# Will this change to a Trainium2 kernel pass its check?

The kernel runs 3 model parts in a row (sdxl, openelm, qwen317) on the 8 cores of one Trainium2 chip. It is written with Tile and Bass and kept as a source tree under src/, which a build step joins into one file. The check builds it, runs it in the instruction-level simulator with the race detector on, and compares the outputs with a reference. The source before the change passes.

## The change

~~~diff
--- a/src/common/consts.py
+++ b/src/common/consts.py
@@ -1,23 +1,27 @@
 from src.common.arena import F32, BF16
 from src.common.kernel import Alu
-VECTORS = {}
-ROWS = 0
-for _name, _n in (("sdxl_g_a", 10), ("sdxl_b_a", 10), ("sdxl_g_c", 10), ("sdxl_b_c", 10), ("sdxl_g_m", 10), ("sdxl_b_m", 10),
-                  ("sdxl_b_gate", 5), ("sdxl_b_up", 5), ("openelm_g_a", 12), ("openelm_g_m", 12), ("qwen317_g_m", 16)):
-    VECTORS[_name] = (ROWS, _n)
-    ROWS += _n
+GROUPS = ((("sdxl_g_a", 10), ("sdxl_b_a", 10)),
+          (("sdxl_g_c", 10), ("sdxl_b_c", 10), ("sdxl_g_m", 10), ("sdxl_b_m", 10), ("sdxl_b_gate", 5), ("sdxl_b_up", 5),
+           ("openelm_g_a", 12), ("openelm_g_m", 12), ("qwen317_g_m", 16)))
+VECTORS, ROWS = {}, [0, 0]
+for _g, _names in enumerate(GROUPS):
+    for _name, _n in _names:
+        VECTORS[_name] = (_g, ROWS[_g], _n)
+        ROWS[_g] += _n
 REGIONS = [
     ("ident", 130048, [128, 128], BF16, "setup", "end"),
     ("pair2", 130560, [128, 128], F32, "setup", "end"),
     ("pair4", 131072, [128, 128], F32, "setup", "end"),
-    ("vecs", 131584, [128, 128], F32, "s_self", "end"),
-    ("vstage", 132096, [128, 128], BF16, "setup", "s_self"),
+    ("vecs0", 131584, [128, 20], F32, "s_self", "s_self"),
+    ("vecs1", 131680, [128, 90], F32, "s_rows", "end"),
+    ("vstage0", 132096, [128, 128], BF16, "setup", "s_self"),
+    ("vstage1", 206720, [128, 128], BF16, "setup", "s_rows"),
     ("epsc", 211904, [128, 2], F32, "setup", "end"),
     ("identf", 211968, [128, 128], F32, "setup", "end"),
 ]
 def make(k):
     t, pool = k.t, k.pool
-    identf, pair2, pair4 = t["identf"], t["pair2"], t["pair4"]
+    identf = t["identf"]
     k.eps = {}
     for i, e in enumerate((1e-5, 1e-6)):
         k.eps[e] = t["epsc"][:, i:i + 1]
@@ -38,23 +42,25 @@
     pool.tensor_copy(t["permE"][:, :].rearrange("p (q m t) -> p q m t", q=4, m=2), identf[:, :].rearrange("p (m q t) -> p q m t", m=2, q=4))
     pool.memset(t["permQ"][:, :], 0.0)
     pool.tensor_copy(t["permQ"][:, :].rearrange("p (q m t) -> p q m t", q=4, m=2)[:, :, 0], identf[:, 0:64].rearrange("p (q t) -> p q t", q=4))
-def small_loads(k):
-    out = []
-    for name, (row, n) in VECTORS.items():
+def small_loads(k, group):
+    out, stage = [], k.t[f"vstage{group}"]
+    for name, (g, row, n) in VECTORS.items():
+        if g != group:
+            continue
         src = k.ins[name].rearrange("(k p) -> k p", p=128)
         if name.startswith("openelm"):
             src = k.ins[name].rearrange("(q j p) -> j q p", p=128, j=3)
-        out.append((k.t["vstage"], k.t["vstage"][row:row + n, :], src))
+        out.append((stage, stage[row:row + n, :], src))
     return out
-def turn_vectors(s):
-    t, n = s.k.t, ROWS
-    ps = s.k.pair[3][:, 1, :].bitcast(BF16)
-    m = s.pe.did(s.pe.eng.transpose(ps[:, 0:n], t["vstage"][0:n, :], t["ident"][0:n, 0:n]))
+def turn_vectors(s, group, bank):
+    t, n = s.k.t, ROWS[group]
+    ps = bank.bitcast(BF16)
+    m = s.pe.did(s.pe.eng.transpose(ps[:, 0:n], t[f"vstage{group}"][0:n, :], t["ident"][0:n, 0:n]))
     def copy():
         s.dve.wait(s.pe, m)
-        return s.dve.did(s.dve.eng.tensor_copy(t["vecs"][:, 0:n], ps[:, 0:n]))
+        return s.dve.did(s.dve.eng.tensor_copy(t[f"vecs{group}"][:, 0:n], ps[:, 0:n]))
     return copy
 def vec(k, name, i=0, n=1):
-    row, _ = VECTORS[name]
-    return k.t["vecs"][:, row + i:row + i + n]
+    group, row, _ = VECTORS[name]
+    return k.t[f"vecs{group}"][:, row + i:row + i + n]
 
--- a/src/common/setup.py
+++ b/src/common/setup.py
@@ -1,21 +1,23 @@
 import concourse.bass as bass
 from src.common import consts
-def small_loads(k):
+def own_rows(k):
     t, ins, pid = k.t, k.ins, k.pid
-    out = consts.small_loads(k)
-    own = lambda ap, pattern, **n: ap.rearrange(pattern, **n)[bass.ds(pid, 1)]
+    out = []
     for c in range(2):
         for h in range(2):
             p0 = 64 * c + 32 * h
             out.append((t["xr"], t["xr"][p0:p0 + 32, :], ins["sdxl_x"][bass.ds(pid * 32 + 256 * h, 32), 640 * c:640 * c + 640]))
-        for i, n in enumerate(("sdxl_b_o", "sdxl_b_co", "sdxl_b_down")):
+    for i, n in enumerate(("sdxl_b_o", "sdxl_b_co", "sdxl_b_down")):
+        for c in range(2):
             out.append((t["bias3"], t["bias3"][64 * c:64 * c + 64, i, :], ins[n][640 * c:640 * c + 640].unsqueeze(0).broadcast_to([64, 640])))
     return out
+def burst(k, name, eng, loads):
+    sem = k.tc.alloc_semaphore(name)
+    tensors = {id(t): t for t, _, _ in loads}
+    with k.tc.tile_critical(name=name, done={(sem, 16 * len(loads)): [t[:] for t in tensors.values()]}):
+        for _, part, source in loads:
+            eng.dma_start(out=part, in_=source).then_inc(sem, 16)
 def load(k, more):
-    loads = small_loads(k) + more
-    sem = k.tc.alloc_semaphore("small")
-    tensors = {id(t): t for t, _, _ in loads}
-    with k.tc.tile_critical(name="small", done={(sem, 16 * len(loads)): [t[:] for t in tensors.values()]}):
-        for _, part, source in loads:
-            k.act.dma_start(out=part, in_=source).then_inc(sem, 16)
+    burst(k, "small_act", k.act, consts.small_loads(k, 0))
+    burst(k, "small_pool", k.pool, own_rows(k) + consts.small_loads(k, 1) + more)
 
--- a/src/common/stream.py
+++ b/src/common/stream.py
@@ -5,11 +5,11 @@
     def __init__(self, k, loads):
         self.k, self.loads, self.i = k, loads, 0
         self.sems = [k.tc.alloc_semaphore(f"stream{i}") for i in range(RING)]
-    def go(self, *steps, hold=None):
+    def go(self, *steps, hold=()):
         k, done, counts = self.k, {}, [0] * RING
         with k.tc.tile_critical(name="stream_" + steps[0], done=done):
-            if hold is not None:
-                k.sp.keepalive_nop([k.sp.lower_ap(k.t[hold][:])])
+            for name in hold:
+                k.sp.keepalive_nop([k.sp.lower_ap(k.t[name][:])])
             for step in steps:
                 for tensor, part, source in self.loads[step]:
                     r = self.i % RING
@@ -19,6 +19,5 @@
                     counts[r] += 16
                     done.setdefault((self.sems[r], counts[r]), []).append(tensor[:])
                     self.i += 1
-            if hold is not None:
-                done[self.sems[r], counts[r]].append(k.t[hold][:])
+            done[self.sems[r], counts[r]].extend(k.t[name][:] for name in hold)
 
--- a/src/main.py
+++ b/src/main.py
@@ -5,7 +5,6 @@
 from src.openelm import attn as e_attn, ffn as e_ffn, hand_over, loads as e_loads, plan as e_plan, qkv as e_qkv, tables
 from src.qwen317 import ffn as q_ffn, intake as q_intake, loads as q_loads, plan as q_plan
 from src.sdxl import attn, cross_kv, ffn, intake, ln1, loads as s_loads, plan as s_plan, rows
-from src.common.exchange import all_gather
 STEPS = ["setup", "s_self", "s_ckv", "s_mix", "s_rows", "s_ag", "s_ffn", "s_rs", "e_in", "e_kv", "e_attn", "e_ag", "e_ffn", "e_rs",
          "q_in", "q_ag", "q_ffn", "q_rs", "q_sum", "end"]
 ALL8, FOUR = ("core_a", "core_b", "hbm"), ("core_a", "core_b")
@@ -26,29 +25,33 @@
     setup.load(k, tables.small_loads(k))
     consts.make(k)
     k.pool.memset(t["mixS"][:], 0.0)
+    intake.run(k)
+    consts.make_more(k)
+    tables.make(k)
     with section(k, "self") as s:
         attn.run(s, ln1.run(s))
     attn.exchange(k)
-    intake.run(k)
-    consts.make_more(k)
-    tables.make(k)
     cross_kv.run(k)
     cross_kv.exchange(k)
-    stream.go("wcq", "wco", "up", hold="mixR")
+    stream.go("wcq", "wco", "gate", hold=["mixR", "ckR", "cvR"])
     rows.run(k)
-    all_gather(k, [(t["h3R"][:], t["h3S"][:].rearrange("p k n -> p (k n)"))])
-    stream.go("down", "e_qkv", "e_wo", hold="h3R")
+    ffn.gather(k)
+    stream.go("up", "down", "e_qkv", "e_wo", hold=["h3R"])
     ffn.run(k)
     ffn.exchange(k)
     hand_over.run(k)
     e_qkv.exchange(k)
     hand_over.copy_out(k)
-    stream.go("e_up", "e_down", hold="kvR")
+    stream.go("e_up", "e_down", hold=["kvR", "y0R"])
     e_attn.run(k)
+    e_ffn.gather(k)
+    stream.go("q_up", "q_down", hold=["e_hR"])
     e_ffn.run(k)
-    stream.go("q_up", "q_down", hold="e_rsR")
+    e_ffn.exchange(k)
     q_intake.run(k)
+    q_ffn.gather(k)
     q_ffn.run(k)
+    q_ffn.exchange(k)
     q_intake.copy_out(k)
     q_ffn.finish(k)
 
--- a/src/openelm/attn.py
+++ b/src/openelm/attn.py
@@ -60,5 +60,5 @@
         s.ready(s.dve, d, t["e_hS"])
         s.finished(s.pe, *(t[x] for x in ("e_qT", "kvR", "ident", "identf", "pair4", "e_mask", "e_v", "e_P", "e_PT", "e_mT", "e_wo", "resid", "e_xn", "ste")), *k.pair)
         s.finished(s.act, *(t[x] for x in ("e_P", "e_PT", "e_mT", "e_xn", "ste", "epsc")), *k.pair)
-        s.finished(s.dve, *(t[x] for x in ("e_v", "e_P", "e_xn", "ste", "vecs", "resid")), *k.pair)
+        s.finished(s.dve, *(t[x] for x in ("e_v", "e_P", "e_xn", "ste", "vecs1", "resid")), *k.pair)
 
--- a/src/openelm/ffn.py
+++ b/src/openelm/ffn.py
@@ -41,7 +41,6 @@
         s.ready(dve, dve.n, src)
 def run(k):
     t = k.t
-    all_gather(k, [(t["e_hR"][:], t["e_hS"][:].rearrange("p k n -> p (k n)"))])
     with section(k, "openelm_ffn") as s:
         s.act.eng.preload_act_table(Act.Silu)
         banks = Banks(s)
@@ -49,6 +48,11 @@
         s.finished(s.pe, t["e_hR"], t["e_wg"], t["e_wu"], t["e_wdn"], t["e_hid"])
         s.finished(s.act, t["e_sil"], *k.pair)
         s.finished(s.dve, t["e_sil"], t["e_hid"], *k.pair)
+def gather(k):
+    t = k.t
+    all_gather(k, [(t["e_hR"][:], t["e_hS"][:].rearrange("p k n -> p (k n)"))])
+def exchange(k):
+    t = k.t
     scatter_sums(k, t["e_rsR"], [t["e_rsS0"], t["e_rsS1"]], 4)
 def finish(s):
     t, pe, dve = s.k.t, s.pe, s.dve
--- a/src/openelm/hand_over.py
+++ b/src/openelm/hand_over.py
@@ -15,7 +15,7 @@
         qkv.turn(s, qkv.rotate(s, n))
         s.finished(s.pe, *(t[x] for x in ("rsR", "identf", "ident", "permS", "pair4", "resid", "y0", "e_hT", "e_wqkv", "e_rot", "e_xn", "ste")), *k.pair)
         s.finished(s.act, *(t[x] for x in ("e_xn", "ste", "epsc", "e_q5")), *k.pair)
-        s.finished(s.dve, *(t[x] for x in ("e_xn", "ste", "vecs", "e_hT", "resid", "e_q5", "e_rot", "e_sq", "e_tmp", "e_tab", "e_qT")), *k.pair)
+        s.finished(s.dve, *(t[x] for x in ("e_xn", "ste", "vecs1", "e_hT", "resid", "e_q5", "e_rot", "e_sq", "e_tmp", "e_tab", "e_qT")), *k.pair)
         s.finished(s.pool, *(t[x] for x in ("e_q5", "e_tmp", "e_tab")))
 def copy_out(k):
     t = k.t
--- a/src/qwen317/ffn.py
+++ b/src/qwen317/ffn.py
@@ -51,15 +51,19 @@
         lane, out = (dve, act)[n % 2], t[f"q_rsS{n}"]
         lane.wait(pe, c)
         s.ready(lane, lane.did(lane.eng.tensor_copy(out[:], ps) if lane is dve else lane.eng.copy(out[:], ps)), out)
+def gather(k):
+    t = k.t
+    all_gather(k, [(t["q_hR"][:], t["q_hS"][:].rearrange("p a n -> p (a n)"))])
 def run(k):
     t = k.t
-    all_gather(k, [(t["q_hR"][:], t["q_hS"][:].rearrange("p a n -> p (a n)"))])
     with section(k, "qwen_ffn") as s:
         s.act.eng.preload_act_table(Act.Silu)
         down(s, up(s, gains(s)))
         s.finished(s.pe, t["q_hT"], t["q_wg"], t["q_wu"], t["q_hn"], t["q_hid"], t["q_wdn"], t["ident"])
-        s.finished(s.act, t["q_hR"], t["q_hT"], t["vecs"], t["q_sil"], *k.pair)
-        s.finished(s.dve, t["q_hR"], t["q_hT"], t["vecs"], t["q_sil"], t["q_hn"], t["q_hid"], *k.pair)
+        s.finished(s.act, t["q_hR"], t["q_hT"], t["vecs1"], t["q_sil"], *k.pair)
+        s.finished(s.dve, t["q_hR"], t["q_hT"], t["vecs1"], t["q_sil"], t["q_hn"], t["q_hid"], *k.pair)
+def exchange(k):
+    t = k.t
     rows = lambda n: t["q_rsR"][16 * n:16 * n + 16]
     send(k, [(rows(n), t[f"q_rsS{n}"][:], "rearrange", "R (S t) f -> S t R f", {}) for n in range(4)], [t["q_rsR"][:]])
 def finish(k):
--- a/src/sdxl/attn.py
+++ b/src/sdxl/attn.py
@@ -93,8 +93,8 @@
     heads.turn(9)
     heads.mix(4)
     s.finished(s.pe, *(t[n] for n in ("s_wq", "s_wk", "s_wv", "hT", "qT", "kT", "v", "PT", "ident")), k.pair[1], k.pair[2], k.pair[3])
-    s.finished(s.act, *(t[n] for n in ("qT", "v", "P", "PT", "mixS", "hT", "junk", "st1", "st2", "vecs", "epsc", "x1", "x3")), *k.pair)
-    s.finished(s.dve, *(t[n] for n in ("kT", "v", "P", "PT", "hT", "st1", "st2", "vecs", "x0", "x1", "x2", "x3", "xn0", "xn1", "xn2", "xn3")), *k.pair)
+    s.finished(s.act, *(t[n] for n in ("qT", "v", "P", "PT", "mixS", "hT", "junk", "st1", "st2", "vecs0", "epsc", "x1", "x3")), *k.pair)
+    s.finished(s.dve, *(t[n] for n in ("kT", "v", "P", "PT", "hT", "st1", "st2", "vecs0", "x0", "x1", "x2", "x3", "xn0", "xn1", "xn2", "xn3")), *k.pair)
 def exchange(k):
     t = k.t
     send(k, [(t["mixR"][:].rearrange("p s (r u) -> p s r u", r=8), t["mixS"][:], "rearrange", "R p S s u -> S p s R u", {})], [t["mixR"][:]])
--- a/src/sdxl/ffn.py
+++ b/src/sdxl/ffn.py
@@ -1,29 +1,35 @@
 from src.common.banks import Banks
 from src.common.consts import vec
-from src.common.exchange import scatter_sums
+from src.common.exchange import all_gather, scatter_sums
 from src.common.kernel import Act, Alu
 from src.common.order import section
 def up(s, banks):
     t, pe, act, dve = s.k.t, s.pe, s.act, s.dve
     h3 = t["h3R"][:].rearrange("p r (k m t) -> p k m r t", k=10, m=4)
-    done = []
-    for i in range(5):
-        counts, taken = [], [banks.take(), banks.take()]
-        for (_, ps), w in zip(taken, (t["s_wg"], t["s_wu"])):
-            for kk in range(10):
-                inst = pe.eng.matmul(ps, w[:, kk, 128 * i:128 * i + 128], h3[:, kk], start=kk == 0, stop=kk == 9)
-            counts.append(pe.did(inst))
-        (gq, gp), (uq, up_) = taken
-        gel = t["gel"][:, i % 2, :]
-        act.wait(pe, counts[0])
+    gates, ups, done = {}, {}, []
+    def product(out, w, i):
+        q, ps = banks.take()
+        for kk in range(10):
+            inst = pe.eng.matmul(ps, w[:, kk, 128 * i:128 * i + 128], h3[:, kk], start=kk == 0, stop=kk == 9)
+        out[i] = q, ps, pe.did(inst)
+    def hidden(i):
+        (gq, gp, g), (uq, up_, u), gel = gates[i], ups[i], t["gel"][:, i % 2, :]
+        act.wait(pe, g)
         if i > 1:
             act.wait(dve, done[i - 2])
         a = act.did(act.eng.activation(gel, gp, Act.Gelu_apprx_tanh, bias=vec(s.k, "sdxl_b_gate", i)))
         banks.read(gq, act, a)
-        dve.wait(pe, counts[1])
+        dve.wait(pe, u)
         dve.wait(act, a)
         done.append(dve.did(dve.eng.scalar_tensor_tensor(out=t["hid"][:, i, :], in0=up_, scalar=vec(s.k, "sdxl_b_up", i), in1=gel, op0=Alu.add, op1=Alu.mult)))
         banks.read(uq, dve, done[i])
+    for i in range(3):
+        product(gates, t["s_wg"], i)
+    for i in range(5):
+        product(ups, t["s_wu"], i)
+        hidden(i)
+        if i + 3 < 5:
+            product(gates, t["s_wg"], i + 3)
     return done
 def down(s, banks, hid):
     t, pe, act, dve = s.k.t, s.pe, s.act, s.dve
@@ -50,8 +56,11 @@
         hid = up(s, banks)
         down(s, banks, hid)
         s.finished(s.pe, t["h3R"], t["s_wg"], t["s_wu"], t["s_wdn"], t["hid"])
-        s.finished(s.act, t["gel"], t["vecs"], *k.pair)
-        s.finished(s.dve, t["gel"], t["hid"], t["vecs"], *k.pair)
+        s.finished(s.act, t["gel"], t["vecs1"], *k.pair)
+        s.finished(s.dve, t["gel"], t["hid"], t["vecs1"], *k.pair)
+def gather(k):
+    t = k.t
+    all_gather(k, [(t["h3R"][:], t["h3S"][:].rearrange("p k n -> p (k n)"))])
 def exchange(k):
     scatter_sums(k, k.t["rsR"], [k.t[f"rsS{m}"] for m in range(4)], 2)
 def finish(s):
--- a/src/sdxl/ln1.py
+++ b/src/sdxl/ln1.py
@@ -51,7 +51,7 @@
 def run(s):
     n, normed = {}, {}
     s.act.eng.preload_act_table_set("natural_log_exp_and_others")
-    copy = turn_vectors(s)
+    copy = turn_vectors(s, 0, s.k.pair[3][:, 1, :])
     n[0] = stats_dve(s, 0)
     n[1] = stats_act(s, 1)
     n[2] = stats_dve(s, 2)
@@ -63,6 +63,6 @@
     normed[2] = normalize(s, 2, n[2])
     normed[3] = normalize(s, 3, n[3])
     second = turn(s, 1, normed)
-    s.finished(s.pe, *(s.k.t[f"xn{j}"] for j in range(4)), s.k.t["ident"], s.k.t["vstage"])
+    s.finished(s.pe, *(s.k.t[f"xn{j}"] for j in range(4)), s.k.t["ident"], s.k.t["vstage0"])
     return first, second
 
--- a/src/sdxl/loads.py
+++ b/src/sdxl/loads.py
@@ -16,7 +16,9 @@
     for n in ("cq", "co"):
         w = tiles(ins["sdxl_w_" + n])
         out["w" + n] = [(t["s_w" + n], t["s_w" + n][:, 5 * i:5 * i + 5, :], w[:, 5 * i:5 * i + 5, :]) for i in range(2)]
-    out["up"] = [(t["s_wg"], t["s_wg"][:], tiles(ins["sdxl_w_gate"])), (t["s_wu"], t["s_wu"][:], tiles(ins["sdxl_w_up"]))]
+    for n in ("gate", "up"):
+        dst, w = t["s_w" + n[0]], tiles(ins["sdxl_w_" + n])
+        out[n] = [(dst, dst[:, 5 * i:5 * i + 5, :], w[:, 5 * i:5 * i + 5, :]) for i in range(2)]
     out["down"] = [(t["s_wdn"], t["s_wdn"][:], tiles(ins["sdxl_w_down"]))]
     return out
 
--- a/src/sdxl/plan.py
+++ b/src/sdxl/plan.py
@@ -35,7 +35,7 @@
     ("xr", 204800, [128, 640], BF16, "setup", "s_ckv"),
     ("mem", 111360, [128, 2048], BF16, "setup", "s_ckv"),
     ("memT", 115456, [128, 16, 128], BF16, "s_ckv", "s_ckv"),
-    ("ckvS", 206080, [128, 320], BF16, "s_ckv", "s_ckv"),
+    ("ckvS", 146432, [128, 320], BF16, "s_ckv", "s_ckv"),
     ("ckT", 147456, [128, 10, 128], BF16, "s_rows", "s_rows"),
     ("c_xn", 150016, [128, 640], BF16, "s_rows", "s_rows"),
     ("h2T", 151296, [128, 10, 64], BF16, "s_rows", "s_rows"),
--- a/src/sdxl/rows.py
+++ b/src/sdxl/rows.py
@@ -1,3 +1,4 @@
+from src.common.consts import turn_vectors
 from src.common.fold import halves, layer_norm, project, turn
 from src.common.kernel import Alu
 from src.common.order import section
@@ -11,8 +12,11 @@
         parts = lambda i: 64 if i % 3 == 2 else 128
         n = project(s, k.pair[0], lambda i: t["mixR"][0:parts(i), i % 3, 64 * (i // 3):64 * (i // 3) + 64],
                     lambda i: t["s_wo"][0:parts(i), i, :], range(12), resid=t["resid"])
+        copy = turn_vectors(s, 1, k.pair[3][:, 1, :])
         n = layer_norm(s, k.pair[0], n, t["c_xn"], t["stl"], k.pair[1][:, 0, :])
+        copied = copy()
         kept = keep(s, k.pair[0], 1)
+        s.dve.wait(s.dve, copied)
         n = turn(s, t["c_xn"], n, t["h2T"], k.pair[1][:, 1, :], "sdxl_g_c", "sdxl_b_c")
         keys = cross_kv.turn_keys(s, k.pair[3])
         q = cross.queries(s, n, keys)
@@ -24,7 +28,7 @@
         n = turn(s, t["f_xn"], n, t["h3S"], k.pair[1][:, 1, :], "sdxl_g_m", "sdxl_b_m")
         s.ready(s.dve, n, t["h3S"])
         s.finished(s.pe, *(t[x] for x in ("mixR", "s_wo", "resid", "identf", "ident", "pair2", "h2T", "s_wcq", "s_wco", "ckR", "cq", "cqT", "ckT",
-                                          "cvR", "cP", "cPT", "cmT", "c_xn", "f_xn", "stl")), *k.pair)
+                                          "cvR", "cP", "cPT", "cmT", "c_xn", "f_xn", "stl", "vstage1")), *k.pair)
         s.finished(s.act, *(t[x] for x in ("cq", "stl", "epsc", "stc", "cP", "cPT", "cmT")))
-        s.finished(s.dve, *(t[x] for x in ("resid", "bias3", "vecs", "h2T", "cq", "cqT", "ckT", "stc", "stl", "cP", "cPT", "cmT", "c_xn", "f_xn")), *k.pair)
+        s.finished(s.dve, *(t[x] for x in ("resid", "bias3", "vecs1", "h2T", "cq", "cqT", "ckT", "stc", "stl", "cP", "cPT", "cmT", "c_xn", "f_xn")), *k.pair)
 
~~~

## Review

The diff moves ckvS from 206080 to 146432 and places vstage1 at 206720 and vecs1 at 131680. This read of src/sdxl/plan.py asks which tiles lie near 146432, 206080 and 206720, and between which steps each of them lives.

~~~text
$ cat -n src/sdxl/plan.py | sed -n '1,75p'
1	from src.common.arena import F32, BF16
2	REGIONS = [
3	    ("s_wq", 0, [128, 10, 320], BF16, "setup", "s_self"),
4	    ("s_wk", 6400, [128, 10, 320], BF16, "setup", "s_self"),
5	    ("s_wv", 12800, [128, 10, 320], BF16, "setup", "s_self"),
6	    ("s_wckv", 19200, [128, 2, 16, 160], BF16, "setup", "s_ckv"),
7	    ("s_wo", 29440, [128, 12, 1280], BF16, "setup", "s_rows"),
8	    ("s_wcq", 60160, [128, 10, 1280], BF16, "setup", "s_rows"),
9	    ("s_wco", 85760, [128, 10, 1280], BF16, "setup", "s_rows"),
10	    ("s_wg", 0, [128, 10, 640], BF16, "s_mix", "s_ffn"),
11	    ("s_wu", 12800, [128, 10, 640], BF16, "s_mix", "s_ffn"),
12	    ("s_wdn", 111360, [128, 5, 1280], BF16, "s_ag", "s_ffn"),
13	    ("permS", 130304, [128, 128], BF16, "setup", "e_in"),
14	    ("stl", 132352, [128, 20], F32, "s_rows", "s_rows"),
15	    ("resid", 133376, [128, 640], F32, "setup", "end"),
16	    ("bias3", 135936, [128, 3, 640], BF16, "setup", "s_rows"),
17	    ("mixR", 139776, [128, 3, 256], BF16, "s_ckv", "s_rows"),
18	    ("ckR", 141312, [128, 8, 160], BF16, "s_ckv", "s_rows"),
19	    ("cvR", 143872, [128, 8, 160], BF16, "s_ckv", "s_rows"),
20	    ("h3R", 146432, [128, 8, 640], BF16, "s_ag", "s_ffn"),
21	    ("rsR", 156672, [128, 8, 640], BF16, "s_rs", "e_in"),
22	    ("y0R", 166912, [128, 8, 640], BF16, "e_kv", "q_in"),
23	    *((f"x{j}", 156672 + 2560 * j, [128, 1280], BF16, "setup", "s_self") for j in range(4)),
24	    *((f"xn{j}", 166912 + 2560 * j, [128, 1280], BF16, "s_self", "s_self") for j in range(4)),
25	    ("junk", 146432, [128, 1280], BF16, "s_self", "s_self"),
26	    ("st1", 132608, [128, 64], F32, "s_self", "s_self"),
27	    ("st2", 132864, [128, 30], F32, "s_self", "s_self"),
28	    ("hT", 177152, [128, 10, 512], BF16, "s_self", "s_self"),
29	    ("qT", 187392, [128, 3, 256], BF16, "s_self", "s_self"),
30	    ("kT", 188928, [128, 3, 512], BF16, "s_self", "s_self"),
31	    ("v", 192000, [128, 4, 320], BF16, "s_self", "s_self"),
32	    ("P", 194560, [128, 4, 512], BF16, "s_self", "s_self"),
33	    ("PT", 198656, [128, 2, 4, 256], BF16, "s_self", "s_self"),
34	    ("mixS", 202752, [128, 8, 3, 32], BF16, "setup", "s_ckv"),
35	    ("xr", 204800, [128, 640], BF16, "setup", "s_ckv"),
36	    ("mem", 111360, [128, 2048], BF16, "setup", "s_ckv"),
37	    ("memT", 115456, [128, 16, 128], BF16, "s_ckv", "s_ckv"),
38	    ("ckvS", 206080, [128, 320], BF16, "s_ckv", "s_ckv"),
39	    ("ckT", 147456, [128, 10, 128], BF16, "s_rows", "s_rows"),
40	    ("c_xn", 150016, [128, 640], BF16, "s_rows", "s_rows"),
41	    ("h2T", 151296, [128, 10, 64], BF16, "s_rows", "s_rows"),
42	    ("cq", 152576, [128, 640], BF16, "s_rows", "s_rows"),
43	    ("cqT", 153856, [128, 10, 64], BF16, "s_rows", "s_rows"),
44	    ("cmT", 155136, [128, 10, 64], BF16, "s_rows", "s_rows"),
45	    ("cP", 194560, [128, 10, 128], BF16, "s_rows", "s_rows"),
46	    ("cPT", 197120, [128, 10, 128], BF16, "s_rows", "s_rows"),
47	    ("stc", 132864, [128, 32], F32, "s_rows", "s_rows"),
48	    ("f_xn", 177152, [128, 640], BF16, "s_rows", "s_rows"),
49	    ("h3S", 178432, [128, 10, 64], BF16, "s_rows", "s_ag"),
50	    ("hid", 187392, [128, 5, 512], BF16, "s_ffn", "s_ffn"),
51	    ("gel", 192512, [128, 2, 512], BF16, "s_ffn", "s_ffn"),
52	    *((f"rsS{m}", 194560 + 2560 * m, [128, 1280], BF16, "s_ffn", "s_rs") for m in range(4)),
53	    ("y0", 204800, [128, 640], BF16, "e_in", "e_kv"),
54	]
~~~

The plan shows ckvS, now at 146432, on the bytes of junk (s_self) before it and of h3R (s_ag) after it, and vstage1 at 206720 past the end of xr. h3R is filled by all_gather, so this grep asks which functions in src/ define or call all_gather, send, scatter_sums, and what the semaphores are.

~~~text
$ grep -rnE 'all_gather|scatter_sums|send\(|alloc_semaphore|tile_critical|keepalive_nop|def finished|def ready|preload_act' src
src/main.py:8:from src.common.exchange import all_gather
src/main.py:39:    all_gather(k, [(t["h3R"][:], t["h3S"][:].rearrange("p k n -> p (k n)"))])
src/sdxl/cross_kv.py:2:from src.common.exchange import all_gather
src/sdxl/cross_kv.py:30:    all_gather(k, [(t["ckR"][:], t["ckvS"][:, 0:160]), (t["cvR"][:], t["ckvS"][:, 160:320])])
src/sdxl/attn.py:100:    send(k, [(t["mixR"][:].rearrange("p s (r u) -> p s r u", r=8), t["mixS"][:], "rearrange", "R p S s u -> S p s R u", {})], [t["mixR"][:]])
src/sdxl/ffn.py:3:from src.common.exchange import scatter_sums
src/sdxl/ffn.py:48:        s.act.eng.preload_act_table(Act.Gelu_apprx_tanh)
src/sdxl/ffn.py:56:    scatter_sums(k, k.t["rsR"], [k.t[f"rsS{m}"] for m in range(4)], 2)
src/sdxl/ln1.py:53:    s.act.eng.preload_act_table_set("natural_log_exp_and_others")
src/qwen317/intake.py:1:from src.common.exchange import all_gather
src/qwen317/intake.py:11:        s.act.eng.preload_act_table_set("natural_log_exp_and_others")
src/qwen317/intake.py:29:    all_gather(k, [(t["y1R"][:], t["y1"][:])], "outputs")
src/qwen317/ffn.py:3:from src.common.exchange import ALL, all_gather, send
src/qwen317/ffn.py:56:    all_gather(k, [(t["q_hR"][:], t["q_hS"][:].rearrange("p a n -> p (a n)"))])
src/qwen317/ffn.py:58:        s.act.eng.preload_act_table(Act.Silu)
src/qwen317/ffn.py:64:    send(k, [(rows(n), t[f"q_rsS{n}"][:], "rearrange", "R (S t) f -> S t R f", {}) for n in range(4)], [t["q_rsR"][:]])
src/qwen317/ffn.py:83:    send(k, [(t["y2R"][32 * q:32 * q + 16], t["y2"][32 * q:32 * q + 16], "repeat", "R p f -> S p R f", {}) for q in range(4)], [t["y2R"][:]])
src/common/stream.py:7:        self.sems = [k.tc.alloc_semaphore(f"stream{i}") for i in range(RING)]
src/common/stream.py:10:        with k.tc.tile_critical(name="stream_" + steps[0], done=done):
src/common/stream.py:12:                k.sp.keepalive_nop([k.sp.lower_ap(k.t[hold][:])])
src/common/order.py:23:    def ready(self, lane, n, *tensors):
src/common/order.py:25:    def finished(self, lane, *tensors):
src/common/order.py:33:    with k.tc.tile_critical(name=name, done=done):
src/common/setup.py:16:    sem = k.tc.alloc_semaphore("small")
src/common/setup.py:18:    with k.tc.tile_critical(name="small", done={(sem, 16 * len(loads)): [t[:] for t in tensors.values()]}):
src/common/exchange.py:2:def send(k, sends, acquire, stream=None):
src/common/exchange.py:9:def all_gather(k, pairs, stream=None):
src/common/exchange.py:10:    send(k, [(dst, src, "repeat", "R p f -> S p R f", {}) for dst, src in pairs], [dst for dst, _ in pairs], stream)
src/common/exchange.py:11:def scatter_sums(k, dst, tiles, parts):
src/common/exchange.py:15:    send(k, sends, [dst[:]])
src/common/kernel.py:13:        self.lanes = {n: Lane(n, e, tc.alloc_semaphore("lane_" + n)) for n, e in
src/openelm/hand_over.py:1:from src.common.exchange import all_gather
src/openelm/hand_over.py:10:        s.act.eng.preload_act_table_set("natural_log_exp_and_others")
src/openelm/hand_over.py:22:    all_gather(k, [(t["y0R"][:], t["y0"][:])], "outputs")
src/openelm/ffn.py:2:from src.common.exchange import all_gather, scatter_sums
src/openelm/ffn.py:44:    all_gather(k, [(t["e_hR"][:], t["e_hS"][:].rearrange("p k n -> p (k n)"))])
src/openelm/ffn.py:46:        s.act.eng.preload_act_table(Act.Silu)
src/openelm/ffn.py:52:    scatter_sums(k, t["e_rsR"], [t["e_rsS0"], t["e_rsS1"]], 4)
src/openelm/qkv.py:65:    send(k, [(t["kvR"][:].rearrange("p j (r e) -> p j r e", r=8), t["e_kvS"][:].rearrange("p (j e) -> p j e", j=3), "repeat",
~~~

The grep showed all_gather and scatter_sums wrapping send, cross_kv.py line 30 sending ckvS, and order.py holding ready and finished. In the diff rows.run puts turn_vectors into pair[3] before cross_kv.turn_keys takes pair[3]. This read of src/sdxl/cross_kv.py asks what turn_keys writes there, after which waits, and how ckvS is written.

~~~text
$ cat -n src/sdxl/cross_kv.py | sed -n '1,60p'
1	from src.common.arena import BF16
2	from src.common.exchange import all_gather
3	from src.common.order import section
4	def run(k):
5	    t = k.t
6	    with section(k, "cross_kv") as s:
7	        pe, act, dve = s.pe, s.act, s.dve
8	        put = []
9	        for half in range(2):
10	            ps = k.pair[3][:, half, :].bitcast(BF16).rearrange("p (k n) -> p k n", k=8)
11	            for i in range(8):
12	                kk = 8 * half + i
13	                inst = pe.eng.transpose(ps[:, i, :], t["mem"][:, 128 * kk:128 * kk + 128], t["ident"][:, :])
14	            n = pe.did(inst)
15	            lane, out = (act, dve)[half], t["memT"][:, 8 * half:8 * half + 8, :]
16	            lane.wait(pe, n)
17	            put.append((lane, lane.did(lane.eng.tensor_copy(out, ps) if half else lane.eng.copy(out, ps))))
18	        ps = k.pair[2][:, 0, 0:320].rearrange("p (a n) -> p a n", a=2)
19	        for kk in range(16):
20	            pe.wait(*put[kk // 8])
21	            inst = pe.eng.matmul(ps, t["memT"][:, kk, :], t["s_wckv"][:, :, kk, :], start=kk == 0, stop=kk == 15)
22	        n = pe.did(inst)
23	        act.wait(pe, n)
24	        act.did(act.eng.copy(t["ckvS"][:, :], k.pair[2][:, 0, 0:320]))
25	        s.finished(pe, t["mem"], t["memT"], t["s_wckv"], t["ident"])
26	        s.finished(act, t["memT"], t["ckvS"], k.pair[3], k.pair[2])
27	        s.finished(dve, t["memT"], k.pair[3])
28	def exchange(k):
29	    t = k.t
30	    all_gather(k, [(t["ckR"][:], t["ckvS"][:, 0:160]), (t["cvR"][:], t["ckvS"][:, 160:320])])
31	def turn_keys(s, pair):
32	    t, pe, dve = s.k.t, s.pe, s.dve
33	    ck = t["ckR"][:].rearrange("p r f -> p (r f)")
34	    for part, n in ((0, 8), (1, 2)):
35	        ps = pair[:, part, :].bitcast(BF16).rearrange("p (k n) -> p k n", k=8)
36	        for i in range(n):
37	            b = 8 * part + i
38	            inst = pe.eng.transpose(ps[:, i, :], ck[:, 128 * b:128 * b + 128], t["ident"][:, :])
39	        dve.wait(pe, pe.did(inst))
40	        m = dve.did(dve.eng.tensor_copy(t["ckT"][:, 8 * part:8 * part + n, :], ps[:, 0:n, :]))
41	    return dve, m
~~~

turn_keys issues transposes into both banks of the pair at line 38 with no wait of the PE before them; line 24 has ACT write ckvS. The vector copy from pair[3] bank 1 must therefore be ordered by what precedes in rows.run. The diff names layer_norm and turn there: this read of src/common/fold.py asks what each makes the PE wait for.

~~~text
$ cat -n src/common/fold.py | sed -n '1,60p'
1	from src.common.arena import BF16
2	from src.common.consts import vec
3	from src.common.kernel import Act, Alu
4	EPS_LN, EPS_RMS = 1e-5, 1e-6
5	def halves(ap):
6	    return ap.rearrange("p (a n) -> p a n", a=2)
7	def project(s, pair, lhs, w, steps, resid=None):
8	    pe, t = s.pe, s.k.t
9	    if resid is not None:
10	        for b in range(2):
11	            pe.eng.matmul(pair[:, b, 0:320], t["identf"][:, :], resid[:, 320 * b:320 * b + 320], start=True, stop=False)
12	    for i in steps:
13	        for b in range(2):
14	            for c in range(2):
15	                col = 640 * c + 320 * b
16	                inst = pe.eng.matmul(pair[64 * c:64 * c + 64, b, 0:320], lhs(i), w(i)[:, col:col + 320],
17	                                     start=resid is None and i == steps[0], stop=i == steps[-1])
18	    return pe.did(inst)
19	def layer_norm(s, pair, n, xn, st, small):
20	    k, pe, act, dve = s.k, s.pe, s.act, s.dve
21	    bn, mom, tot = st[:, 0:12].rearrange("p (a b) -> p a b", b=6), st[:, 12:14], st[:, 14:18]
22	    dve.wait(pe, n)
23	    for b in range(2):
24	        m = dve.did(dve.eng.bn_stats(out=bn[:, b, :], in_=pair[:, b, 0:320]))
25	    dve.wait(dve, m)
26	    dve.wait(dve, dve.did(dve.eng.bn_aggr(out=mom, in_=bn)))
27	    m = dve.did(dve.eng.scalar_tensor_tensor(out=mom[:, 1:2], in0=mom[:, 0:1], scalar=mom[:, 0:1], in1=mom[:, 1:2], op0=Alu.mult, op1=Alu.add))
28	    pe.wait(dve, m)
29	    m = pe.did(pe.eng.matmul(small[:, 0:2], k.t["pair2"][:, :], mom, start=True, stop=True))
30	    dve.wait(pe, m)
31	    dve.wait(dve, dve.did(dve.eng.tensor_copy(tot[:, 0:2], small[:, 0:2])))
32	    m = dve.did(dve.eng.scalar_tensor_tensor(out=tot[:, 2:3], in0=tot[:, 0:1], scalar=tot[:, 0:1], in1=tot[:, 1:2], op0=Alu.mult, op1=Alu.subtract))
33	    act.wait(dve, m)
34	    r = tot[:, 3:4]
35	    act.wait(act, act.did(act.eng.activation(r, tot[:, 2:3], Act.Ln, scale=-1.0, bias=k.eps[EPS_LN])))
36	    m = act.did(act.eng.activation(r, r, Act.Exp, scale=-0.5))
37	    dve.wait(act, m)
38	    return dve.did(dve.eng.tensor_scalar(out=halves(xn[:]), in0=pair[:, :, 0:320], scalar1=tot[:, 0:1], scalar2=r, op0=Alu.subtract, op1=Alu.mult))
39	def turn(s, xn, n, out, bank, gain, bias):
40	    k, pe, act, dve = s.k, s.pe, s.act, s.dve
41	    ps = bank.bitcast(BF16)[:, 0:640].rearrange("p (j n) -> p j n", j=5)
42	    pe.wait(dve, n)
43	    for j in range(5):
44	        inst = pe.eng.transpose(ps[:, j, :], xn[:, 128 * j:128 * j + 128], k.t["ident"][:, :])
45	    m = pe.did(inst)
46	    dve.wait(pe, m)
47	    for c in range(2):
48	        for j in range(5):
49	            m = dve.did(dve.eng.tensor_scalar(out=out[:, 5 * c + j, :], in0=ps[:, j, 64 * c:64 * c + 64], scalar1=vec(k, gain, 5 * c + j),
50	                                              scalar2=vec(k, bias, 5 * c + j), op0=Alu.mult, op1=Alu.add))
51	    return m
~~~

fold.turn at line 42 makes the PE wait for the count n passed in, which layer_norm returns from its line 38; the diff calls copy() after that, so n does not cover the copy. Does anything in src/sdxl/rows.py, such as keep or its place before turn, make the PE wait for a later DVE count before turn_keys?

~~~text
$ cat -n src/sdxl/rows.py | sed -n '1,45p'
1	from src.common.fold import halves, layer_norm, project, turn
2	from src.common.kernel import Alu
3	from src.common.order import section
4	from src.sdxl import cross, cross_kv
5	def keep(s, pair, i):
6	    t, dve = s.k.t, s.dve
7	    return dve.did(dve.eng.tensor_tensor(out=halves(t["resid"][:]), in0=pair[:, :, 0:320], in1=halves(t["bias3"][:, i, :]), op=Alu.add))
8	def run(k):
9	    t = k.t
10	    with section(k, "rows") as s:
11	        parts = lambda i: 64 if i % 3 == 2 else 128
12	        n = project(s, k.pair[0], lambda i: t["mixR"][0:parts(i), i % 3, 64 * (i // 3):64 * (i // 3) + 64],
13	                    lambda i: t["s_wo"][0:parts(i), i, :], range(12), resid=t["resid"])
14	        n = layer_norm(s, k.pair[0], n, t["c_xn"], t["stl"], k.pair[1][:, 0, :])
15	        kept = keep(s, k.pair[0], 1)
16	        n = turn(s, t["c_xn"], n, t["h2T"], k.pair[1][:, 1, :], "sdxl_g_c", "sdxl_b_c")
17	        keys = cross_kv.turn_keys(s, k.pair[3])
18	        q = cross.queries(s, n, keys)
19	        cross.attend(s, q, keys)
20	        s.pe.wait(s.dve, kept)
21	        n = project(s, k.pair[0], lambda i: t["cmT"][:, i, :], lambda i: t["s_wco"][:, i, :], range(10), resid=t["resid"])
22	        n = layer_norm(s, k.pair[0], n, t["f_xn"], t["stl"], k.pair[1][:, 0, :])
23	        kept = keep(s, k.pair[0], 2)
24	        n = turn(s, t["f_xn"], n, t["h3S"], k.pair[1][:, 1, :], "sdxl_g_m", "sdxl_b_m")
25	        s.ready(s.dve, n, t["h3S"])
26	        s.finished(s.pe, *(t[x] for x in ("mixR", "s_wo", "resid", "identf", "ident", "pair2", "h2T", "s_wcq", "s_wco", "ckR", "cq", "cqT", "ckT",
27	                                          "cvR", "cP", "cPT", "cmT", "c_xn", "f_xn", "stl")), *k.pair)
28	        s.finished(s.act, *(t[x] for x in ("cq", "stl", "epsc", "stc", "cP", "cPT", "cmT")))
29	        s.finished(s.dve, *(t[x] for x in ("resid", "bias3", "vecs", "h2T", "cq", "cqT", "ckT", "stc", "stl", "cP", "cPT", "cmT", "c_xn", "f_xn")), *k.pair)
~~~

The open question on turn_keys needs the meaning of a lane's wait and of finished. This read of src/common/order.py, named by the grep for ready and finished, asks how wait, did and finished turn into semaphore counts.

~~~text
$ cat -n src/common/order.py | sed -n '1,50p'
1	from contextlib import contextmanager
2	class Lane:
3	    def __init__(self, name, eng, sem):
4	        self.name, self.eng, self.sem = name, eng, sem
5	        self.start()
6	    def start(self):
7	        self.n, self.seen = 0, {}
8	    def did(self, inst):
9	        inst.then_inc(self.sem, 1)
10	        self.n += 1
11	        return self.n
12	    def wait(self, lane, n=None):
13	        n = lane.n if n is None else n
14	        if self.seen.get(lane.name, 0) < n:
15	            self.eng.wait_ge(lane.sem, n)
16	            self.seen[lane.name] = n
17	class Section:
18	    def __init__(self, k, done):
19	        self.k, self.done, self.last = k, done, []
20	        self.pe, self.act, self.dve, self.pool = (k.lanes[n] for n in ("pe", "act", "dve", "pool"))
21	        for lane in k.lanes.values():
22	            lane.start()
23	    def ready(self, lane, n, *tensors):
24	        self.done.setdefault((lane.sem, n), []).extend(t[:] for t in tensors)
25	    def finished(self, lane, *tensors):
26	        self.last.append((lane, tensors))
27	    def close(self):
28	        for lane, tensors in self.last:
29	            self.ready(lane, lane.n, *tensors)
30	@contextmanager
31	def section(k, name):
32	    done = {}
33	    with k.tc.tile_critical(name=name, done=done):
34	        s = Section(k, done)
35	        yield s
36	        s.close()
~~~

rows.py line 20 has the call of the PE's wait for kept after cross.attend, and order.py line 15 waits only to the count given: neither covers copied before turn_keys. Still open are ckvS under h3R, vstage1, the intake order and the banks. For ckvS, how does src/common/exchange.py keep a remote write to h3R off bytes that are still being sent?

~~~text
$ cat -n src/common/exchange.py | sed -n '1,40p'
1	ALL = [list(range(8))]
2	def send(k, sends, acquire, stream=None):
3	    with k.tc.collective(replica_groups=ALL, shared_outs=acquire, sems=1, stream=stream) as cc:
4	        (recv,) = cc.sems
5	        inc = 0
6	        for dst, src, kind, pattern, sizes in sends:
7	            inc += cc.remote_dma_broadcast_einops(dst, src, remote_sem=recv, sizes=sizes or None, **{kind: pattern})
8	        cc.wait_inc(recv, inc, acquire=acquire)
9	def all_gather(k, pairs, stream=None):
10	    send(k, [(dst, src, "repeat", "R p f -> S p R f", {}) for dst, src in pairs], [dst for dst, _ in pairs], stream)
11	def scatter_sums(k, dst, tiles, parts):
12	    rows = 16 * parts
13	    sends = [(dst[rows * m:rows * m + rows].rearrange_multi_partition("(c t) r f -> c t r f", c=parts), src[:], "rearrange",
14	              "R (S t) (c f) -> S c t R f", dict(c=parts)) for m, src in enumerate(tiles)]
15	    send(k, sends, [dst[:]])
~~~

exchange.py hands each destination to collective as shared_outs, so the guard of h3R lies in the library; those lines did not show how it holds ckvS. For memory, which regions in src/ start between 200000 and 219999, or between 130000 and 132999, or at 146000 to 147999, so as to meet vstage1, vecs0, vecs1, vstage0 or ckvS?

~~~text
$ grep -rnE '\b(20[0-9]{4}|21[0-9]{4}|13[0-2][0-9]{3}|14[67][0-9]{3})\b' src
src/sdxl/plan.py:13:    ("permS", 130304, [128, 128], BF16, "setup", "e_in"),
src/sdxl/plan.py:14:    ("stl", 132352, [128, 20], F32, "s_rows", "s_rows"),
src/sdxl/plan.py:20:    ("h3R", 146432, [128, 8, 640], BF16, "s_ag", "s_ffn"),
src/sdxl/plan.py:25:    ("junk", 146432, [128, 1280], BF16, "s_self", "s_self"),
src/sdxl/plan.py:26:    ("st1", 132608, [128, 64], F32, "s_self", "s_self"),
src/sdxl/plan.py:27:    ("st2", 132864, [128, 30], F32, "s_self", "s_self"),
src/sdxl/plan.py:34:    ("mixS", 202752, [128, 8, 3, 32], BF16, "setup", "s_ckv"),
src/sdxl/plan.py:35:    ("xr", 204800, [128, 640], BF16, "setup", "s_ckv"),
src/sdxl/plan.py:38:    ("ckvS", 206080, [128, 320], BF16, "s_ckv", "s_ckv"),
src/sdxl/plan.py:39:    ("ckT", 147456, [128, 10, 128], BF16, "s_rows", "s_rows"),
src/sdxl/plan.py:47:    ("stc", 132864, [128, 32], F32, "s_rows", "s_rows"),
src/sdxl/plan.py:53:    ("y0", 204800, [128, 640], BF16, "e_in", "e_kv"),
src/qwen317/plan.py:6:    ("permQ", 211136, [128, 128], BF16, "setup", "q_sum"),
src/qwen317/plan.py:17:    ("y2", 201728, [128, 512], BF16, "q_sum", "end"),
src/common/arena.py:3:SLAB = 212480
src/common/consts.py:10:    ("ident", 130048, [128, 128], BF16, "setup", "end"),
src/common/consts.py:11:    ("pair2", 130560, [128, 128], F32, "setup", "end"),
src/common/consts.py:12:    ("pair4", 131072, [128, 128], F32, "setup", "end"),
src/common/consts.py:13:    ("vecs", 131584, [128, 128], F32, "s_self", "end"),
src/common/consts.py:14:    ("vstage", 132096, [128, 128], BF16, "setup", "s_self"),
src/common/consts.py:15:    ("epsc", 211904, [128, 2], F32, "setup", "end"),
src/common/consts.py:16:    ("identf", 211968, [128, 128], F32, "setup", "end"),
src/openelm/plan.py:8:    ("e_tab", 207360, [96, 4, 5, 32], F32, "s_ckv", "e_in"),
src/openelm/plan.py:9:    ("e_mask", 209920, [128, 256], BF16, "s_ckv", "e_attn"),
src/openelm/plan.py:10:    ("permE", 210432, [128, 128], BF16, "setup", "q_in"),
src/openelm/plan.py:11:    ("e_cs", 210688, [96, 2, 32], BF16, "setup", "s_ckv"),
src/openelm/plan.py:12:    ("e_g", 210816, [96, 2, 64], BF16, "setup", "s_ckv"),
src/openelm/plan.py:13:    ("e_iq", 211072, [128, 1], F32, "setup", "s_ckv"),
src/openelm/plan.py:14:    ("e_ik", 201728, [128, 256], F32, "s_ckv", "s_ckv"),
src/openelm/plan.py:16:    ("e_hR", 146432, [128, 8, 384], BF16, "e_ag", "e_ffn"),
src/openelm/plan.py:19:    ("ste", 132352, [128, 32], F32, "e_in", "q_in"),
src/openelm/plan.py:36:    ("y1", 200704, [128, 384], BF16, "q_in", "q_ag"),
~~~

The grep shows nothing else on 206720 to 206976 nor under vecs0 and vecs1 in setup to s_rows. But e_ik lies at 201728 in s_ckv, inside PT's 198656 to 202752 of s_self, and the diff moves tables.make ahead of section self. Does src/common/arena.py turn those steps into allocation order and waits?

~~~text
$ cat -n src/common/arena.py | sed -n '1,60p'
1	from concourse import mybir
2	F32, BF16 = mybir.dt.float32, mybir.dt.bfloat16
3	SLAB = 212480
4	SIZE = {F32: 4, BF16: 2}
5	class Arena:
6	    def __init__(self, nc, steps):
7	        self.nc, self.steps, self.regions, self.at = nc, steps, [], {}
8	        slab = nc.alloc_sbuf_tensor("arena", [128, SLAB // 4], F32)
9	        self.base = nc.lookup_mloc(slab).addr
10	        self.pair = [nc.alloc_psum_tensor(f"pair{i}", [128, 2, 512], F32) for i in range(4)]
11	    def place(self, name, offset, shape, dtype, first, last):
12	        size = SIZE[dtype]
13	        for n in shape[1:]:
14	            size *= n
15	        a, b = self.steps.index(first), self.steps.index(last)
16	        assert a <= b and name not in self.at, f"{name}: {first} comes after {last}, or a name used twice"
17	        assert offset % 32 == 0 and offset + size <= SLAB, f"{name}: [{offset}, {offset + size}) does not fit"
18	        for other, lo, hi, c, d in self.regions:
19	            clash = offset < hi and lo < offset + size and a <= d and c <= b
20	            assert not clash, f"{name} and {other} share bytes while both are live"
21	        self.regions.append((name, offset, offset + size, a, b))
22	        self.at[name] = self.nc.alloc_sbuf_tensor_at(name, list(shape), dtype, offset=self.base + offset)
23	    def place_all(self, table):
24	        for row in table:
25	            self.place(*row)
26	    def __getitem__(self, name):
27	        return self.at[name]
~~~

arena.py line 22 gives each tile a fixed address, and lines 18 to 20 check the table of steps, so moving calls raises no assertion there; waits for shared bytes are left to Tile. Which lines of src/ touch e_ik, xr, vecs or vstage or call vec?

~~~text
$ grep -rnE 'vec\(|"vecs"|"vstage"|e_ik|"xr"|VECTORS|ROWS|"e_tab"|"e_mask"' src
src/sdxl/intake.py:4:    k.pool.tensor_tensor(out=t["resid"][:], in0=t["xr"][:], in1=t["bias3"][:, 0, :], op=Alu.add)
src/sdxl/attn.py:96:    s.finished(s.act, *(t[n] for n in ("qT", "v", "P", "PT", "mixS", "hT", "junk", "st1", "st2", "vecs", "epsc", "x1", "x3")), *k.pair)
src/sdxl/attn.py:97:    s.finished(s.dve, *(t[n] for n in ("kT", "v", "P", "PT", "hT", "st1", "st2", "vecs", "x0", "x1", "x2", "x3", "xn0", "xn1", "xn2", "xn3")), *k.pair)
src/sdxl/rows.py:29:        s.finished(s.dve, *(t[x] for x in ("resid", "bias3", "vecs", "h2T", "cq", "cqT", "ckT", "stc", "stl", "cP", "cPT", "cmT", "c_xn", "f_xn")), *k.pair)
src/sdxl/plan.py:35:    ("xr", 204800, [128, 640], BF16, "setup", "s_ckv"),
src/sdxl/ffn.py:21:        a = act.did(act.eng.activation(gel, gp, Act.Gelu_apprx_tanh, bias=vec(s.k, "sdxl_b_gate", i)))
src/sdxl/ffn.py:25:        done.append(dve.did(dve.eng.scalar_tensor_tensor(out=t["hid"][:, i, :], in0=up_, scalar=vec(s.k, "sdxl_b_up", i), in1=gel, op0=Alu.add, op1=Alu.mult)))
src/sdxl/ffn.py:53:        s.finished(s.act, t["gel"], t["vecs"], *k.pair)
src/sdxl/ffn.py:54:        s.finished(s.dve, t["gel"], t["hid"], t["vecs"], *k.pair)
src/sdxl/ln1.py:43:        g, b = vec(k, "sdxl_g_a", kk), vec(k, "sdxl_b_a", kk)
src/sdxl/ln1.py:66:    s.finished(s.pe, *(s.k.t[f"xn{j}"] for j in range(4)), s.k.t["ident"], s.k.t["vstage"])
src/qwen317/ffn.py:12:        dst, g = t["q_hT"][:, i, :].rearrange("p (r n) -> p r n", r=8), vec(s.k, "qwen317_g_m", i)
src/qwen317/ffn.py:61:        s.finished(s.act, t["q_hR"], t["q_hT"], t["vecs"], t["q_sil"], *k.pair)
src/qwen317/ffn.py:62:        s.finished(s.dve, t["q_hR"], t["q_hT"], t["vecs"], t["q_sil"], t["q_hn"], t["q_hid"], *k.pair)
src/common/setup.py:10:            out.append((t["xr"], t["xr"][p0:p0 + 32, :], ins["sdxl_x"][bass.ds(pid * 32 + 256 * h, 32), 640 * c:640 * c + 640]))
src/common/consts.py:3:VECTORS = {}
src/common/consts.py:4:ROWS = 0
src/common/consts.py:7:    VECTORS[_name] = (ROWS, _n)
src/common/consts.py:8:    ROWS += _n
src/common/consts.py:13:    ("vecs", 131584, [128, 128], F32, "s_self", "end"),
src/common/consts.py:14:    ("vstage", 132096, [128, 128], BF16, "setup", "s_self"),
src/common/consts.py:43:    for name, (row, n) in VECTORS.items():
src/common/consts.py:47:        out.append((k.t["vstage"], k.t["vstage"][row:row + n, :], src))
src/common/consts.py:50:    t, n = s.k.t, ROWS
src/common/consts.py:52:    m = s.pe.did(s.pe.eng.transpose(ps[:, 0:n], t["vstage"][0:n, :], t["ident"][0:n, 0:n]))
src/common/consts.py:55:        return s.dve.did(s.dve.eng.tensor_copy(t["vecs"][:, 0:n], ps[:, 0:n]))
src/common/consts.py:57:def vec(k, name, i=0, n=1):
src/common/consts.py:58:    row, _ = VECTORS[name]
src/common/consts.py:59:    return k.t["vecs"][:, row + i:row + i + n]
src/common/fold.py:49:            m = dve.did(dve.eng.tensor_scalar(out=out[:, 5 * c + j, :], in0=ps[:, j, 64 * c:64 * c + 64], scalar1=vec(k, gain, 5 * c + j),
src/common/fold.py:50:                                              scalar2=vec(k, bias, 5 * c + j), op0=Alu.mult, op1=Alu.add))
src/openelm/tables.py:22:    pool.iota(t["e_ik"][:], pattern=[[16, 8], [128, 2], [1, 16]], base=0, channel_multiplier=0, allow_small_or_imprecise_dtypes=True)
src/openelm/tables.py:23:    pool.tensor_scalar(out=t["e_mask"][:], in0=t["e_ik"][:], scalar1=t["e_iq"][:, 0:1], scalar2=-1e30, op0=Alu.is_gt, op1=Alu.mult)
src/openelm/tables.py:28:            pool.tensor_tensor(out=t["e_tab"][:, kind, h0:h0 + n, :], in0=g, in1=cs, op=Alu.mult)
src/openelm/tables.py:29:    pool.tensor_scalar(out=t["e_tab"][:, :, 0:4, :], in0=t["e_tab"][:, :, 0:4, :], scalar1=0.125, scalar2=None, op0=Alu.mult)
src/openelm/attn.py:15:        scored.append(pe.did(pe.eng.matmul(ps, t["ident"][:, :], t["e_mask"][:, :], start=False, stop=True)))
src/openelm/attn.py:61:        s.finished(s.pe, *(t[x] for x in ("e_qT", "kvR", "ident", "identf", "pair4", "e_mask", "e_v", "e_P", "e_PT", "e_mT", "e_wo", "resid", "e_xn", "ste")), *k.pair)
src/openelm/attn.py:63:        s.finished(s.dve, *(t[x] for x in ("e_v", "e_P", "e_xn", "ste", "vecs", "resid")), *k.pair)
src/openelm/rows.py:8:    g = vec(s.k, gain, 0, 12).unsqueeze(2).broadcast_to([128, 12, 32])
src/openelm/hand_over.py:18:        s.finished(s.dve, *(t[x] for x in ("e_xn", "ste", "vecs", "e_hT", "resid", "e_q5", "e_rot", "e_sq", "e_tmp", "e_tab", "e_qT")), *k.pair)
(45 lines in all)
~~~

The diff rewrites the product order in src/sdxl/ffn.py so that up to three gate banks wait for a reader while one up bank is taken. How many banks does the Banks class in src/common/banks.py, imported by that file, rotate over, and can take return a bank whose reader has not been issued?

~~~text
$ cat -n src/common/banks.py | sed -n '1,40p'
1	class Banks:
2	    def __init__(self, s, order=range(8)):
3	        self.s, self.order, self.i, self.free = s, list(order), 0, {}
4	    def take(self):
5	        q = self.order[self.i % len(self.order)]
6	        self.i += 1
7	        if q in self.free:
8	            self.s.pe.wait(*self.free[q])
9	        return q, self.s.k.pair[q // 2][:, q % 2, :]
10	    def read(self, q, lane, n):
11	        self.free[q] = (lane, n)
12	        return lane, n
~~~

Banks rotates over 8 by default and take skips its wait only where no read is recorded; ten products with reads of the first pair issued before the ninth take close that hazard if the caller keeps the default. In the vec grep, ln1.py line 43 reads sdxl_g_a and sdxl_b_a, which the diff puts in group 0. On which terms does the race detector call a PSUM overwrite unordered?

~~~text
$ grep -rnE 'race detector|[Rr]ace.?detect|happens.before|vector clock|data race' docs
(library or docs, not printed)
~~~

The docs grep answers for PSUM: line 206 of memories/02-psum.md says that unordered accesses of two engines to one bank and quadrant are reported by the simulator's race detector, and line 189 names a matmul against a copy by VectorE.

## Verdict

1. The change turns the group 1 vectors inside rows.run through pair[3][:, 1, :]. Before, the one turn ran in ln1.run, in section self.
2. DVE copies that bank after layer_norm has returned count n (fold.py line 38), so the copy has count n+1 and keep n+2.
3. fold.turn makes the PE wait for n (line 42). The added s.dve.wait holds DVE, not the PE; Lane.wait (order.py lines 12-16), given a count, covers none after it.
4. turn_keys (cross_kv.py lines 34-38) then transposes into pair[3] bank 0 and, for part 1, bank 1, without a PE wait. The call of the PE's wait for kept stands after cross.attend (rows.py line 20). So the transpose into bank 1 and the copy out of it are unordered. This weighs most: the detector should report a PSUM bank conflict, a data race.
5. vecs1 read by DVE is closed by s.dve.wait(s.dve, copied).
6. Memory: vstage1 ends at 206720 + 128*2 = 206976, below e_tab at 207360 and above xr's end, 204800 + 640*2 = 206080. ckvS ends at 146432 + 320*2 = 147072, below ckT at 147456; closed for placement by arena.py lines 18-20.
7. Banks has 8 by default (banks.py line 2); the order of the argument in ffn.run was not read, so this stays open, likely harmless.
8. Open: ckvS under h3R while it is sent, e_ik under PT, holds and pool order lie in Tile; likely ordered there.

Forecast: data race.

## The check

~~~text
tile_stack_sdxl_openelm_qwen317.py: 33 modules, 1365 lines
E   concourse.bass_interp.WorkerRaceCondition: Worker process crashed during simulation: 1 (exit code 1), 2 (exit code 1), 3 (exit code 1), 4 (exit code 1), 5 (exit code 1), 6 (exit code 1), 7 (exit code 1), 8 (exit code 1)
E   Worker 1 raised bass_rust.PsumBankConflict: PSUM bank conflict (core 0): PE WRITE(pair3) and the earlier DVE READ(pair3) both use PSUM bank 7, partitions 0-31, and nothing orders them: the earlier instruction is DVE instruction #73 and engine PE is only synchronized with DVE instructions through #72. Two engines may not access one 2048-byte PSUM bank within the same 32-partition quadrant at the same time, reads included and whether or not their bytes overlap (here partitions 0-127 on DVE and 0-127 on PE): the bank is one single-ported RAM per partition and the hardware does not arbitrate. On trn2 the NEFF runs to completion and NRT reports TRAINIUM_NC_ERROR_TYPE_PSUM_COLLISION (NRT_EXEC_COMPLETED_WITH_ERR, code 1004), a colliding read can return corrupted data and a colliding Activation or DVE write is mostly dropped; measured for every pairing of a PE write, an Activation read or write and a DVE read or write in one block, clean across quadrants and across banks. Order the two with a semaphore wait, or put them on different banks. (neuron-cc's scheduler fences such pairs, in a p
E   Prior Instruction I-935 : DVE TensorCopy wait:S[lane_act]>=45 out=[dt.float32@timed_kernel/vecs1_105_set:[[90, 128], [1, 90]]] in=[dt.bfloat16@pair3_set+1024:[[2048, 128], [1, 90]]]  update:S[lane_dve]++1 layer=timed_kernel
E   Current Instruction I-965 :  PE Matmult out=[dt.bfloat16@pair3_set+1024:[[2048, 128], [1, 128]]] in=[dt.bfloat16@timed_kernel/ident_101_set:[[128, 128], [1, 128]], dt.bfloat16@timed_kernel/ckR_125_set+1024:[[1280, 128], [1, 128]]] start_tensor_calc=True stop_tensor_calc=True is_transpose=True tile_size=(128, 128) tile_position=(0, 0)  layer=timed_kernel
E   Prior READ AP: PhysicalAccessPattern(ap=[[2048, 128], [1, 90]], offset=1024, dtype=dt.bfloat16, dynamic_ap_info=None, memref='pair3', memsetref='pair3_set', shape_register=None, bass_ap=None)
E   Current WRITE AP: PhysicalAccessPattern(ap=[[2048, 128], [1, 128]], offset=1024, dtype=dt.bfloat16, dynamic_ap_info=None, memref='pair3', memsetref='pair3_set', shape_register=None, bass_ap=None)
E   Prior Instruction Traceback:
E     File "test_sim_stack_sdxl_openelm_qwen317.py", line 1161, in test_tile_stack_sdxl_openelm_qwen317
E       _rtest()
E     File "test_sim_stack_sdxl_openelm_qwen317.py", line 867, in test_tile_stack_sdxl_openelm_qwen317
E       _ret = tile_stack_sdxl_openelm_qwen317_kernel(tc, ins, outs)
E     File "src/main.py:37, in tile_stack_sdxl_openelm_qwen317_kernel
E       sdxl_rows__run(k)
E     File "src/sdxl/rows.py:17, in sdxl_rows__run
E       copied = copy()
E     File "src/common/consts.py:61, in copy
E       return s.dve.did(s.dve.eng.tensor_copy(t[f"vecs{group}"][:, 0:n], ps[:, 0:n]))
E   Current Instruction Traceback:
E     File "test_sim_stack_sdxl_openelm_qwen317.py", line 1161, in test_tile_stack_sdxl_openelm_qwen317
E       _rtest()
E     File "test_sim_stack_sdxl_openelm_qwen317.py", line 867, in test_tile_stack_sdxl_openelm_qwen317
E       _ret = tile_stack_sdxl_openelm_qwen317_kernel(tc, ins, outs)
E     File "src/main.py:37, in tile_stack_sdxl_openelm_qwen317_kernel
E       sdxl_rows__run(k)
E     File "src/sdxl/rows.py:21, in sdxl_rows__run
E       keys = sdxl_cross_kv__turn_keys(s, k.pair[3])
E     File "src/sdxl/cross_kv.py:38, in sdxl_cross_kv__turn_keys
E       inst = pe.eng.transpose(ps[:, i, :], ck[:, 128 * b:128 * b + 128], t["ident"][:, :])
E   (The other workers' errors are in this exception's `raised`, and on stderr.)
1 failed
~~~

## Finding the cause

The run confirmed a PsumBankConflict on PSUM bank 7: the PE transpose at cross_kv.py line 38 against the DVE copy of consts.py line 61, with the PE synchronized through DVE #72 and the copy #73. Which lines of the changed src/sdxl/rows.py stand between the copy and turn_keys, and does any of them make the PE wait?

~~~text
$ cat -n src/sdxl/rows.py | sed -n '9,36p'
9	def run(k):
10	    t = k.t
11	    with section(k, "rows") as s:
12	        parts = lambda i: 64 if i % 3 == 2 else 128
13	        n = project(s, k.pair[0], lambda i: t["mixR"][0:parts(i), i % 3, 64 * (i // 3):64 * (i // 3) + 64],
14	                    lambda i: t["s_wo"][0:parts(i), i, :], range(12), resid=t["resid"])
15	        copy = turn_vectors(s, 1, k.pair[3][:, 1, :])
16	        n = layer_norm(s, k.pair[0], n, t["c_xn"], t["stl"], k.pair[1][:, 0, :])
17	        copied = copy()
18	        kept = keep(s, k.pair[0], 1)
19	        s.dve.wait(s.dve, copied)
20	        n = turn(s, t["c_xn"], n, t["h2T"], k.pair[1][:, 1, :], "sdxl_g_c", "sdxl_b_c")
21	        keys = cross_kv.turn_keys(s, k.pair[3])
22	        q = cross.queries(s, n, keys)
23	        cross.attend(s, q, keys)
24	        s.pe.wait(s.dve, kept)
25	        n = project(s, k.pair[0], lambda i: t["cmT"][:, i, :], lambda i: t["s_wco"][:, i, :], range(10), resid=t["resid"])
26	        n = layer_norm(s, k.pair[0], n, t["f_xn"], t["stl"], k.pair[1][:, 0, :])
27	        kept = keep(s, k.pair[0], 2)
28	        n = turn(s, t["f_xn"], n, t["h3S"], k.pair[1][:, 1, :], "sdxl_g_m", "sdxl_b_m")
29	        s.ready(s.dve, n, t["h3S"])
30	        s.finished(s.pe, *(t[x] for x in ("mixR", "s_wo", "resid", "identf", "ident", "pair2", "h2T", "s_wcq", "s_wco", "ckR", "cq", "cqT", "ckT",
31	                                          "cvR", "cP", "cPT", "cmT", "c_xn", "f_xn", "stl", "vstage1")), *k.pair)
32	        s.finished(s.act, *(t[x] for x in ("cq", "stl", "epsc", "stc", "cP", "cPT", "cmT")))
33	        s.finished(s.dve, *(t[x] for x in ("resid", "bias3", "vecs1", "h2T", "cq", "cqT", "ckT", "stc", "stl", "cP", "cPT", "cmT", "c_xn", "f_xn")), *k.pair)
~~~

The changed rows.py has the copy at line 17, keep at 18, a wait of DVE on itself at 19, turn at 20 and turn_keys at 21; none of those lines has the PE wait for copied. Does a wait of the PE on DVE for copied, set between turn and turn_keys, remove the conflict and let the check pass?

The message names a PE write to PSUM bank 7, which is pair[3] bank 1, against an unordered DVE read of it. layer_norm returns its DVE count n (#72) at rows.py line 16. Line 17 then issues the copy of the group 1 vectors (#73). turn makes the PE wait for n at fold.py line 42, and line 19 makes DVE alone wait for copied. turn_keys (rows.py line 21, cross_kv.py line 38) transposes the last two key blocks into bank 1 while the PE knows DVE only through #72. The wait on kept at line 24 comes too late. The change set this off when it put turn_vectors into rows.run on pair[3][:, 1, :] (line 15) without a PE wait for the copy.

~~~diff
--- a/src/sdxl/rows.py
+++ b/src/sdxl/rows.py
@@ -18,6 +18,7 @@
         kept = keep(s, k.pair[0], 1)
         s.dve.wait(s.dve, copied)
         n = turn(s, t["c_xn"], n, t["h2T"], k.pair[1][:, 1, :], "sdxl_g_c", "sdxl_b_c")
+        s.pe.wait(s.dve, copied)
         keys = cross_kv.turn_keys(s, k.pair[3])
         q = cross.queries(s, n, keys)
         cross.attend(s, q, keys)
~~~

The PE waits for DVE #73 after the transposes of turn and before turn_keys, so the conflict on bank 7 should be gone. DVE issues the copy before it waits for turn, so no deadlock should follow. The check should likely pass, unless a part left open before fails.

~~~text
tile_stack_sdxl_openelm_qwen317.py: 33 modules, 1366 lines
Relative error of output 0 in the simulator: 5.079e-03
Relative error of output 1 in the simulator: 6.381e-03
Relative error of output 2 in the simulator: 7.505e-03
1 passed
~~~

## Why

The change has rows.run turn the group 1 vectors through pair[3] bank 1, and DVE copies them from there into vecs1 right behind the instruction whose count n layer_norm returns. fold.turn makes the PE wait for n, one count short of the copy; the added s.dve.wait(s.dve, copied) holds DVE, not the PE. turn_keys in src/sdxl/cross_kv.py then transposes into that bank. The run of the change raised PsumBankConflict on bank 7: the copy was DVE #73, the PE synchronized through #72. With s.pe.wait(s.dve, copied) alone added before turn_keys, the check passed.

To carry away: here turn_keys' transposes into pair[3] bank 1 failed while the PE had waited only for the DVE count before the copy, and held once it waited for the copy's own count; the source before, with no such copy in rows.run, passed.

Read before the verdict: src/sdxl/plan.py:1-75, src/sdxl/cross_kv.py:1-60, src/common/fold.py:1-60, src/sdxl/rows.py:1-45, src/common/order.py:1-50, src/common/exchange.py:1-40, src/common/arena.py:1-60, src/common/banks.py:1-40.
